# Will this change to a Trainium2 kernel pass its check?

The kernel runs 3 model parts in a row (beit, dsv2, gptneo) on the 8 cores of one Trainium2 chip. It is written with Tile and Bass and kept as a source tree under src/, which a build step joins into one file. The check builds it, runs it in the instruction-level simulator with the race detector on, and compares the outputs with a reference. The source before the change passes.

## The change

~~~diff
--- a/src/beit/finish.py
+++ b/src/beit/finish.py
@@ -1,26 +1,48 @@
 from concourse import mybir
 from src.common.consts import first_column
-from src.common.norms import inv_sqrt
 ALU = mybir.AluOpType
-def run(nc, arena, c, t):
+ACT = mybir.ActivationFunctionType
+SUM = (1, 2, 4, 5)
+def run(nc, arena, c, t, s):
     ls = first_column("beit_ls_m")
-    y = arena.bank(1)
-    for r in range(8):
-        nc.tensor.matmul(y, c.eye[:], t.yall[:, r, :, :], start=r == 0, stop=r == 7)
-    for k in range(8):
-        nc.vector.scalar_tensor_tensor(t.y0T[:, 0, k, :], y[:, k * 64:(k + 1) * 64], c.cols_a[:, ls + k:ls + k + 1],
-                                       t.x1bT[:, k, :], ALU.mult, ALU.add)
-    nc.vector.tensor_tensor(t.sq[:], t.y0T[:, 0, :, :].rearrange("p k t -> p (k t)"),
-                            t.y0T[:, 0, :, :].rearrange("p k t -> p (k t)"), ALU.mult)
-    nc.gpsimd.tensor_copy(t.y0T[:, 1, :, :], t.y0T[:, 0, :, :])
-    ss = arena.bank(2, 64)
-    for k in range(8):
-        nc.tensor.matmul(ss, c.ones[:], t.sq[:, k * 64:(k + 1) * 64], start=k == 0, stop=k == 7)
-    inv_sqrt(nc, t.rinv[:], ss, c.eps6[:], 1.0 / 1024)
-    nc.vector.tensor_tensor(t.h0T[:, :, :], t.y0T[:, 0, :, :], t.rinv[:, :].unsqueeze(1).broadcast_to([128, 8, 64]), ALU.mult)
-def natural(nc, arena, c, t):
+    ss = arena.bank(6, 64)
+    for p in range(4):
+        y, part = arena.bank(SUM[p], 128), getattr(t, f"yall{p}")
+        for r in range(8):
+            mm = nc.tensor.matmul(y, c.eye[:], part[:, r, :, :], start=r == 0, stop=r == 7)
+        mm.then_inc(s.pe, 1)
+        nc.vector.wait_ge(s.pe, p + 1 if p == 0 else 2 * p)
+        for k in (2 * p, 2 * p + 1):
+            last = nc.vector.scalar_tensor_tensor(t.y0T[:, 0, k, :], y[:, (k % 2) * 64:(k % 2 + 1) * 64], c.cols_a[:, ls + k:ls + k + 1],
+                                                  t.x1bT[:, k, :], ALU.mult, ALU.add)
+        last.then_inc(s.dve, 1)
+        nc.vector.wait_ge(s.dve, 2 * p + 1)
+        own = t.y0T[:, 0, 2 * p:2 * p + 2, :].rearrange("p k t -> p (k t)")
+        nc.vector.tensor_tensor(t.sq[:, p * 128:(p + 1) * 128], own, own, ALU.mult).then_inc(s.dve, 1)
+        if p:
+            squares(nc, c, t, s, ss, p - 1)
+    squares(nc, c, t, s, ss, 3)
+    nc.gpsimd.wait_ge(s.dve, 7)
+    nc.gpsimd.tensor_copy(t.y0T[:, 1, :, :], t.y0T[:, 0, :, :]).then_inc(s.pool, 1)
+    nc.scalar.wait_ge(s.pe, 8)
+    nc.scalar.activation(t.rinv[:], ss, ACT.Ln, bias=c.eps6[:], scale=1.0 / 1024).then_inc(s.act, 1)
+    nc.scalar.wait_ge(s.act, 1)
+    nc.scalar.activation(t.rinv[:], t.rinv[:], ACT.Exp, scale=-0.5).then_inc(s.act, 1)
+    nc.vector.wait_ge(s.act, 2)
+    nc.vector.tensor_tensor(t.h0T[:, :, :], t.y0T[:, 0, :, :], t.rinv[:, :].unsqueeze(1).broadcast_to([128, 8, 64]),
+                            ALU.mult).then_inc(s.dve, 1)
+    return 8, 2, 9, 1
+def squares(nc, c, t, s, ss, p):
+    nc.tensor.wait_ge(s.dve, 2 * p + 2)
+    for k in (2 * p, 2 * p + 1):
+        mm = nc.tensor.matmul(ss, c.ones[:], t.sq[:, k * 64:(k + 1) * 64], start=k == 0, stop=k == 7)
+    mm.then_inc(s.pe, 1)
+def natural(nc, arena, c, t, s):
     tp = arena.bank16(3)
     for k in range(8):
-        nc.tensor.transpose(tp[0:64, k * 128:(k + 1) * 128], t.y0T[:, 0, k, :], c.eye[:])
-    nc.vector.tensor_copy(t.y0[:], tp[0:64, :])
+        turn = nc.tensor.transpose(tp[0:64, k * 128:(k + 1) * 128], t.y0T[:, 0, k, :], c.eye[:])
+    turn.then_inc(s.pe, 1)
+    nc.vector.wait_ge(s.pe, 1)
+    nc.vector.tensor_copy(t.y0[:], tp[0:64, :]).then_inc(s.dve, 1)
+    return 1, 0, 1, 0
 
--- a/src/beit/mlp.py
+++ b/src/beit/mlp.py
@@ -1,22 +1,38 @@
 from concourse import mybir
+from src.beit.loads import WDN, WUP
 from src.common.consts import first_column
+from src.common.sems import RING
 ACT = mybir.ActivationFunctionType
-def up(nc, arena, c, t):
+UP, DOWN = (1, 2, 4, 5), (0, 3, 6, 7)
+def up(nc, arena, c, t, s):
     b = first_column("beit_b_up")
+    nc.tensor.wait_ge(s.ring[WUP % RING], 16 * (WUP // RING + 1))
+    for k in range(4):
+        for m in range(4):
+            nc.tensor.matmul(arena.bank(UP[m]), t.wup[:, k, m * 128:(m + 1) * 128], t.hall0[:, :, k, :], start=k == 0, stop=False)
     for m in range(4):
-        for k in range(8):
-            nc.tensor.matmul(arena.bank(1 + m), t.wup[:, k, m * 128:(m + 1) * 128], t.hall[:, :, k, :],
-                             start=k == 0, stop=k == 7)
-        nc.scalar.activation(t.hid[:, m, :], arena.bank(1 + m), ACT.Gelu_apprx_tanh, bias=c.cols_a[:, b + m:b + m + 1],
-                             scale=1.0)
-def down(nc, arena, t):
+        for k in range(4):
+            mm = nc.tensor.matmul(arena.bank(UP[m]), t.wup[:, 4 + k, m * 128:(m + 1) * 128], t.hall1[:, :, k, :], start=False, stop=k == 3)
+        mm.then_inc(s.pe, 1)
+        nc.scalar.wait_ge(s.pe, m + 1)
+        nc.scalar.activation(t.hid[:, m, :], arena.bank(UP[m]), ACT.Gelu_apprx_tanh, bias=c.cols_a[:, b + m:b + m + 1],
+                             scale=1.0).then_inc(s.act, 1)
+    return 4, 4, 0, 0
+def down(nc, arena, t, s, at):
+    pe, act, dve, pool = at
+    nc.tensor.wait_ge(s.ring[WDN % RING], 16 * (WDN // RING + 1))
     for f in range(8):
-        out = arena.bank((5, 6, 7, 0)[f % 4])
+        out = arena.bank(DOWN[f % 4])
+        if f >= 4:
+            nc.tensor.wait_ge((s.dve, s.act)[f % 2], (dve, act)[f % 2] + f // 2 - 1)
         for k in range(4):
-            nc.tensor.matmul(out, t.wdn[:, k, f * 128:(f + 1) * 128], t.hid[:, k, :], start=k == 0, stop=k == 3)
-        dst, src = t.ysrc[:, :, f, :], out.rearrange("p (s t) -> p s t", s=8)
-        if f % 2:
-            nc.scalar.copy(dst, src)
-        else:
-            nc.vector.tensor_copy(dst, src)
+            if f == 0:
+                nc.tensor.wait_ge(s.act, act - 3 + k)
+            mm = nc.tensor.matmul(out, t.wdn[:, k, f * 128:(f + 1) * 128], t.hid[:, k, :], start=k == 0, stop=k == 3)
+        mm.then_inc(s.pe, 1)
+        dst, src = getattr(t, f"ysrc{f // 2}")[:, :, f % 2, :], out.rearrange("p (s t) -> p s t", s=8)
+        engine = (nc.vector, nc.scalar)[f % 2]
+        engine.wait_ge(s.pe, pe + f + 1)
+        (nc.scalar.copy if f % 2 else nc.vector.tensor_copy)(dst, src).then_inc((s.dve, s.act)[f % 2], 1)
+    return pe + 8, act + 4, dve + 4, pool
 
--- a/src/beit/out_proj.py
+++ b/src/beit/out_proj.py
@@ -1,39 +1,75 @@
 import concourse.bass as bass
 from concourse import mybir
+from src.beit.loads import WO
 from src.common.consts import first_column
-from src.common.norms import inv_sqrt, row_stats
+from src.common.sems import RING
 ALU = mybir.AluOpType
 ACT = mybir.ActivationFunctionType
-def load(nc, t, ins, pid):
-    nc.scalar.dma_start(t.bob[:], ins["beit_b_o"][:].partition_broadcast(64))
-    nc.scalar.dma_start(t.xown[:], ins["beit_x"][bass.ds(pid * 64, 64), :])
-def residual(nc, t, ins):
-    nc.scalar.dma_start(t.lsa[:], ins["beit_ls_a"][:].partition_broadcast(64))
-    nc.gpsimd.tensor_tensor(t.xres[:], t.bob[:], t.lsa[:], ALU.mult)
-    nc.gpsimd.tensor_tensor(t.xres[:], t.xres[:], t.xown[:], ALU.add)
-def run(nc, arena, c, t):
+def load(nc, t, ins):
+    pid = nc.gpsimd.partition_id()
+    nc.gpsimd.dma_start(t.bob[:], ins["beit_b_o"][:].partition_broadcast(64))
+    nc.gpsimd.dma_start(t.lsa[:], ins["beit_ls_a"][:].partition_broadcast(64))
+    nc.gpsimd.dma_start(t.xown[:], ins["beit_x"][bass.ds(pid * 64, 64), :])
+def residual(nc, c, t, s):
+    bd, ls = first_column("beit_b_down"), first_column("beit_ls_m")
+    nc.gpsimd.tensor_tensor(t.xres[:], t.bob[:], t.lsa[:], ALU.mult).then_inc(s.pool, 1)
+    nc.gpsimd.wait_ge(s.pool, 1)
+    nc.gpsimd.tensor_tensor(t.xres[:], t.xres[:], t.xown[:], ALU.add).then_inc(s.pool, 1)
+    nc.gpsimd.tensor_tensor(t.bls[:], c.cols_a[:, bd:bd + 8], c.cols_a[:, ls:ls + 8], ALU.mult).then_inc(s.pool, 1)
+    return 0, 0, 0, 3
+def project(nc, arena, t, s):
+    nc.tensor.wait_ge(s.ring[WO % RING], 16 * (WO // RING + 1))
+    for n in range(2):
+        out, cols = arena.bank(5 + n, rows=64), slice(n * 512, (n + 1) * 512)
+        for k in range(8):
+            mm = nc.tensor.matmul(out, t.mixr[:, k, :], t.wo[:, k, cols], start=k == 0, stop=k == 7)
+        mm.then_inc(s.pe, 1)
+        nc.vector.wait_ge(s.pe, n + 1)
+        nc.vector.tensor_tensor(t.x1[:, cols], out, t.lsa[:, cols], ALU.mult).then_inc(s.dve, 1)
+        nc.vector.wait_ge(s.dve, 3 * n + 1)
+        nc.vector.tensor_tensor(t.x1[:, cols], t.x1[:, cols], t.xres[:, cols], ALU.add).then_inc(s.dve, 1)
+        nc.vector.wait_ge(s.dve, 3 * n + 2)
+        nc.vector.bn_stats(t.stats[0:64, 0, n, :], t.x1[:, cols]).then_inc(s.dve, 1)
+    return 2, 0, 6, 0
+def norm(nc, arena, c, t, s, at):
+    pe, act, dve, pool = at
     g, b = first_column("beit_g_m"), first_column("beit_b_m")
-    bd, ls = first_column("beit_b_down"), first_column("beit_ls_m")
-    for n in range(2):
-        out = arena.bank(5 + n, rows=64)
-        for k in range(8):
-            nc.tensor.matmul(out, t.mixr[:, k, :], t.wo[:, k, n * 512:(n + 1) * 512], start=k == 0, stop=k == 7)
+    nc.vector.wait_ge(s.dve, dve)
+    nc.vector.bn_aggr(t.aggr[0:64, 0, :], t.stats[0:64, 0, :, :]).then_inc(s.dve, 1)
+    mean, rstd = t.aggr[0:64, 0, 0:1], t.small[0:64, 0:1]
+    nc.scalar.wait_ge(s.dve, dve + 1)
+    nc.scalar.activation(rstd, t.aggr[0:64, 0, 1:2], ACT.Ln, bias=c.eps6[0:64, :]).then_inc(s.act, 1)
+    nc.scalar.wait_ge(s.act, act + 1)
+    nc.scalar.activation(rstd, rstd, ACT.Exp, scale=-0.5).then_inc(s.act, 1)
+    nc.vector.wait_ge(s.act, act + 2)
+    for n, bank, hs in ((0, 7, t.hs0), (1, 3, t.hs1)):
         cols = slice(n * 512, (n + 1) * 512)
-        nc.vector.tensor_tensor(t.x1[:, cols], out, t.lsa[:, cols], ALU.mult)
-        nc.vector.tensor_tensor(t.x1[:, cols], t.x1[:, cols], t.xres[:, cols], ALU.add)
-    row_stats(nc, t.stats[0:64, 0, :, :], t.aggr[0:64, 0, :], t.x1[:])
-    inv_sqrt(nc, t.small[0:64, 0:1], t.aggr[0:64, 0, 1:2], c.eps6[0:64, :])
-    nc.vector.tensor_scalar(t.hn[:], t.x1[:], t.aggr[0:64, 0, 0:1], t.small[0:64, 0:1], ALU.subtract, ALU.mult)
-    tp = arena.bank16(7)
-    for k in range(8):
-        nc.tensor.transpose(tp[:, k * 64:(k + 1) * 64], t.hn[:, k * 128:(k + 1) * 128], c.eye[0:64, 0:64])
-    for k in range(8):
-        nc.vector.tensor_scalar(t.hs[:, k, :], tp[:, k * 64:(k + 1) * 64], c.cols_a[:, g + k:g + k + 1],
-                                c.cols_a[:, b + k:b + k + 1], ALU.mult, ALU.add)
-    nc.vector.tensor_tensor(t.bls[:], c.cols_a[:, bd:bd + 8], c.cols_a[:, ls:ls + 8], ALU.mult)
+        nc.vector.tensor_scalar(t.hn[:, cols], t.x1[:, cols], mean, rstd, ALU.subtract, ALU.mult).then_inc(s.dve, 1)
+        nc.tensor.wait_ge(s.dve, dve + 2 + n)
+        tp = arena.bank16(bank)
+        for k in range(4):
+            at_k = n * 512 + k * 128
+            turn = nc.tensor.transpose(tp[:, k * 64:(k + 1) * 64], t.hn[:, at_k:at_k + 128], c.eye[0:64, 0:64])
+        turn.then_inc(s.pe, 1)
+    for n, bank, hs in ((0, 7, t.hs0), (1, 3, t.hs1)):
+        tp = arena.bank16(bank)
+        (nc.scalar, nc.vector)[n].wait_ge(s.pe, pe + 1 + n)
+        for k in range(4):
+            src, gain, bias = tp[:, k * 64:(k + 1) * 64], c.cols_a[:, g + n * 4 + k:g + n * 4 + k + 1], c.cols_a[:, b + n * 4 + k:b + n * 4 + k + 1]
+            if n:
+                last = nc.vector.tensor_scalar(hs[:, k, :], src, gain, bias, ALU.mult, ALU.add)
+            else:
+                last = nc.scalar.activation(hs[:, k, :], src, ACT.Identity, bias=bias, scale=gain)
+        last.then_inc((s.act, s.dve)[n], 1)
+    return pe + 2, act + 3, dve + 4, pool
+def turn_residual(nc, arena, c, t, s, at):
+    pe, act, dve, pool = at
     xt = arena.bank(0)
     for k in range(8):
-        nc.tensor.transpose(xt[:, k * 64:(k + 1) * 64], t.x1[:, k * 128:(k + 1) * 128], c.eye32[0:64, 0:64])
-    for k in range(8):
-        nc.scalar.activation(t.x1bT[:, k, :], xt[:, k * 64:(k + 1) * 64], ACT.Identity, bias=t.bls[:, k:k + 1], scale=1.0)
+        turn = nc.tensor.transpose(xt[:, k * 64:(k + 1) * 64], t.x1[:, k * 128:(k + 1) * 128], c.eye32[0:64, 0:64])
+    turn.then_inc(s.pe, 1)
+    nc.vector.wait_ge(s.pe, pe + 1)
+    nc.vector.tensor_tensor(t.x1bT[:], xt.rearrange("p (k t) -> p k t", k=8), t.bls[:].unsqueeze(2).broadcast_to([128, 8, 64]),
+                            ALU.add).then_inc(s.dve, 1)
+    return pe + 1, act, dve + 1, pool
 
--- a/src/beit/plan.py
+++ b/src/beit/plan.py
@@ -18,16 +18,24 @@
     "beit.p": ("act", 0, [128, 3, 512], BF16),
     "beit.x1": ("down", 16384, [64, 1024], F32),
     "beit.hn": ("down", 20480, [64, 1024], BF16),
-    "beit.lsa": ("up", 4096, [64, 1024], BF16),
     "beit.bob": ("up", 0, [64, 1024], BF16),
     "beit.xown": ("up", 2048, [64, 1024], BF16),
+    "beit.lsa": ("up", 4096, [64, 1024], BF16),
     "beit.xres": ("up", 6144, [64, 1024], F32),
-    "beit.mixr": ("act", 7168, [128, 8, 64], BF16),
-    "beit.hs": ("act", 8192, [128, 8, 64], BF16),
+    "beit.hs0": ("act", 8192, [128, 4, 64], BF16),
+    "beit.hs1": ("act", 8704, [128, 4, 64], BF16),
     "beit.x1bT": ("act", 9216, [128, 8, 64], F32),
-    "beit.hall": ("down", 0, [128, 8, 8, 64], BF16),
-    "beit.ysrc": ("down", 8192, [128, 8, 8, 64], BF16),
-    "beit.yall": ("down", 16384, [128, 8, 8, 64], BF16),
+    "beit.hall0": ("up", 10240, [128, 8, 4, 64], BF16),
+    "beit.hall1": ("up", 14336, [128, 8, 4, 64], BF16),
+    "beit.yall0": ("up", 18432, [128, 8, 2, 64], BF16),
+    "beit.yall1": ("up", 20480, [128, 8, 2, 64], BF16),
+    "beit.yall2": ("up", 22528, [128, 8, 2, 64], BF16),
+    "beit.yall3": ("up", 24576, [128, 8, 2, 64], BF16),
+    "beit.mixr": ("up", 26624, [128, 8, 64], BF16),
+    "beit.ysrc0": ("down", 8192, [128, 8, 2, 64], BF16),
+    "beit.ysrc1": ("down", 10240, [128, 8, 2, 64], BF16),
+    "beit.ysrc2": ("down", 12288, [128, 8, 2, 64], BF16),
+    "beit.ysrc3": ("down", 14336, [128, 8, 2, 64], BF16),
     "beit.hid": ("down", 24576, [128, 4, 512], BF16),
     "beit.y0T": ("act", 11264, [128, 2, 8, 64], BF16),
     "beit.h0T": ("act", 8192, [128, 8, 64], BF16),
--- a/src/common/exchange.py
+++ b/src/common/exchange.py
@@ -1,5 +1,11 @@
 CORES = 8
 EVERY = [list(range(CORES))]
+def gather(cc, n, dst, src, pattern="R p c -> S p R c"):
+    inc = cc.remote_dma_broadcast_einops(dst, src, remote_sem=cc.sems[n], repeat=pattern)
+    cc.wait_inc(cc.sems[n], inc, acquire=[dst])
+def scatter(cc, n, dst, src, pattern="R p S c -> S p R c"):
+    inc = cc.remote_dma_broadcast_einops(dst, src, remote_sem=cc.sems[n], rearrange=pattern)
+    cc.wait_inc(cc.sems[n], inc, acquire=[dst])
 def exchange(tc, dst, src, **pattern):
     with tc.collective(replica_groups=EVERY, shared_outs=[dst], sems=1) as cc:
         inc = cc.remote_dma_broadcast_einops(dst, src, remote_sem=cc.sems[0], **pattern)
--- a/src/schedule.py
+++ b/src/schedule.py
@@ -27,7 +27,7 @@
 from src.gptneo import qkv as g_qkv
 from src.gptneo import weights as g_weights
 from src.common.arena import BF16, Arena, Names
-from src.common.exchange import exchange
+from src.common.exchange import EVERY, exchange, gather, scatter
 from src.common.sems import Sems, settle
 def run(tc, ins, outs):
     nc = tc.nc
@@ -36,7 +36,7 @@
     pid = nc.partition_id()
     consts.build(nc, c)
     s = Sems(tc)
-    t = beit(tc, nc, arena, c, s, ins, outs, pid)
+    t = beit(tc, nc, arena, c, s, ins, outs)
     d = dsv2(tc, nc, arena, c, ins, outs, pid, t)
     gptneo(tc, nc, arena, c, ins, outs, d)
 def gptneo(tc, nc, arena, c, ins, outs, d):
@@ -82,7 +82,7 @@
     exchange(tc, rows[:, :].rearrange("(a p) c -> p a c", p=128), d.y1n[:], repeat="R p a c -> S p a (R c)")
     nc.sync.dma_start(outs[1][:, :], rows[:, :])
     return d
-def beit(tc, nc, arena, c, s, ins, outs, pid):
+def beit(tc, nc, arena, c, s, ins, outs):
     t = Names(arena, b_plan.TABLE)
     nc.scalar.preload_act_table_set("natural_log_exp_and_others")
     loads = b_loads.loads(t, ins)
@@ -91,23 +91,54 @@
         nc.sync.nop().then_inc(s.sp, 1)
     consts.load_columns(nc, arena, c, ins, "a", 7)
     b_attention.load(nc, t, ins)
-    b_out.load(nc, t, ins, pid)
+    b_out.load(nc, t, ins)
+    land = [t.mixr, t.hall0, t.hall1, t.yall0, t.yall1, t.yall2, t.yall3]
+    with tc.collective(replica_groups=EVERY, shared_outs=[x[:] for x in land], sems=7) as cc:
+        done = {}
+        with tc.tile_critical(name="beit_res", done=done):
+            at = b_out.residual(nc, c, t, s)
+            settle(done, s, at, [t.xres, t.bob, t.lsa, t.xown, t.bls, c.cols_a])
+        done = {}
+        with tc.tile_critical(name="beit_in", done=done):
+            at = b_norm.run(nc, arena, c, t, s)
+            at = b_qkv.run(nc, arena, c, t, s, at)
+            at = b_attention.run(nc, arena, c, t, s, at)
+            settle(done, s, at, [t.x, t.h, t.hT, t.stats, t.aggr, t.small, t.wq, t.wk, t.wv, t.qT, t.kT, t.v, t.p, t.pt, t.mixT, t.hank,
+                                 c.eye, c.flip, c.cols_a, c.eps6, *arena.banks])
+        scatter(cc, 0, t.mixr[:], t.mixT[:], "R p (S c) -> S p R c")
+        done = {}
+        with tc.tile_critical(name="beit_out", done=done):
+            at = b_out.project(nc, arena, t, s)
+            at = b_out.norm(nc, arena, c, t, s, at)
+            done[(s.act, at[1])] = [t.hs0[:]]
+            done[(s.dve, at[2])] = [t.hs1[:]]
+            at = b_out.turn_residual(nc, arena, c, t, s, at)
+            settle(done, s, at, [t.mixr, t.wo, t.lsa, t.xres, t.x1, t.stats, t.aggr, t.small, t.hn, t.x1bT, t.bls,
+                                 c.eye, c.eye32, c.cols_a, c.eps6, *[arena.banks[i] for i in (0, 3, 5, 6, 7)]])
+        for p in range(2):
+            gather(cc, 1 + p, getattr(t, f"hall{p}")[:].rearrange("p r k c -> p r (k c)"),
+                   getattr(t, f"hs{p}")[:].rearrange("p k c -> p (k c)"))
+        done = {}
+        with tc.tile_critical(name="beit_mlp", done=done):
+            at = b_mlp.up(nc, arena, c, t, s)
+            at = b_mlp.down(nc, arena, t, s, at)
+            for p in range(4):
+                done.setdefault((s.dve, at[2] - 3 + p), []).append(getattr(t, f"ysrc{p}")[:])
+                done.setdefault((s.act, at[1] - 3 + p), []).append(getattr(t, f"ysrc{p}")[:])
+            settle(done, s, at, [t.hall0, t.hall1, t.wup, t.wdn, t.hid, c.cols_a, *arena.banks])
+        for p in range(4):
+            scatter(cc, 3 + p, getattr(t, f"yall{p}")[:].rearrange("p r k c -> p r (k c)"),
+                    getattr(t, f"ysrc{p}")[:].rearrange("p s k c -> p s (k c)"))
+        nc.scalar.preload_act_table_set("natural_log_exp_and_others")
+        done = {}
+        with tc.tile_critical(name="beit_end", done=done):
+            at = b_finish.run(nc, arena, c, t, s)
+            settle(done, s, at, [t.yall0, t.yall1, t.yall2, t.yall3, t.y0T, t.x1bT, t.sq, t.rinv, t.h0T, c.eye, c.ones, c.cols_a, c.eps6,
+                                 *[arena.banks[i] for i in (1, 2, 4, 5, 6)]])
     done = {}
-    with tc.tile_critical(name="beit_in", done=done):
-        at = b_norm.run(nc, arena, c, t, s)
-        at = b_qkv.run(nc, arena, c, t, s, at)
-        at = b_attention.run(nc, arena, c, t, s, at)
-        settle(done, s, at, [t.x, t.h, t.hT, t.stats, t.aggr, t.small, t.wq, t.wk, t.wv, t.qT, t.kT, t.v, t.p, t.pt, t.mixT, t.hank,
-                             c.eye, c.flip, c.cols_a, c.eps6, *arena.banks])
-    b_out.residual(nc, t, ins)
-    exchange(tc, t.mixr[:], t.mixT[:], rearrange="R p (S c) -> S p R c")
-    b_out.run(nc, arena, c, t)
-    exchange(tc, t.hall[:].rearrange("p r k c -> p r (k c)"), t.hs[:].rearrange("p k c -> p (k c)"), repeat="R p c -> S p R c")
-    b_mlp.up(nc, arena, c, t)
-    b_mlp.down(nc, arena, t)
-    exchange(tc, t.yall[:].rearrange("p r k c -> p r (k c)"), t.ysrc[:].rearrange("p s k c -> p s (k c)"), rearrange="R p S c -> S p R c")
-    b_finish.run(nc, arena, c, t)
-    b_finish.natural(nc, arena, c, t)
+    with tc.tile_critical(name="beit_rows", done=done):
+        at = b_finish.natural(nc, arena, c, t, s)
+        settle(done, s, at, [t.y0T, t.y0, c.eye, arena.banks[3]])
     rows = nc.dram_tensor("y0_rows", [512, 1024], BF16)
     exchange(tc, rows[:, :], t.y0[:], repeat="R p c -> S (R p) c")
     nc.sync.dma_start(outs[0][:, :], rows[:, :])
~~~

## Review

The diff makes src/beit/mlp.py and src/beit/out_proj.py import WDN, WUP and WO from src.beit.loads and wait on s.ring[W % RING] for 16 * (W // RING + 1). This read of src/beit/loads.py asks which index, ring slot and queue each weight load has, and what the loads wait for before they write.

~~~text
$ cat -n src/beit/loads.py | sed -n '1,60p'
1	X, WQ, WK, WV, WO, WUP, WDN = 0, 4, 5, 6, 7, 8, 9
2	END = 10
3	def tiles(ap):
4	    return ap.rearrange("(k p) n -> p k n", p=128)
5	def loads(t, ins):
6	    x = [(t.x[:, i, :], ins["beit_x"][i * 128:(i + 1) * 128, :]) for i in range(4)]
7	    w = (("wq", "w_q"), ("wk", "w_k"), ("wv", "w_v"), ("wo", "w_o"), ("wup", "w_up"), ("wdn", "w_down"))
8	    return x + [(getattr(t, a)[:], tiles(ins["beit_" + b][:, :])) for a, b in w]
9	def tensors(t):
10	    return [t.x, t.wq, t.wk, t.wv, t.wo, t.wup, t.wdn]
~~~

The lines gave indices WO 7, WUP 8 and WDN 9 among ten loads, but did not show the ring slot, the queue or any wait. From RING, s.ring and settle in the diff, this grep asks where over src/ the ring is defined and incremented, who streams the loads, and where settle and Sems are written.

~~~text
$ grep -rnE 'RING|\.ring|def settle|class Sems|stream|b_loads|s\.sp\b|END\b' src
src/schedule.py:10:from src.beit import loads as b_loads
src/schedule.py:11:from src.common import consts, stream
src/schedule.py:88:    loads = b_loads.loads(t, ins)
src/schedule.py:89:    with tc.tile_critical(name="beit_loads", done={(s.sp, 1): [x[:] for x in b_loads.tensors(t)]}):
src/schedule.py:90:        stream.issue(nc, s, loads, 0, b_loads.END)
src/schedule.py:91:        nc.sync.nop().then_inc(s.sp, 1)
src/common/arena.py:4:BASE, END = 16640, 229344
src/common/arena.py:15:assert all(a + n <= END - BASE for a, n in REGIONS.values())
src/common/arena.py:19:        slab = nc.alloc_sbuf_tensor("arena", [P, END - BASE - 64], mybir.dt.uint8)
src/common/stream.py:1:from src.common.sems import RING
src/common/stream.py:5:        if n >= RING:
src/common/stream.py:6:            nc.sync.wait_ge(s.ring[n % RING], 16 * (n // RING))
src/common/stream.py:7:        nc.sync.dma_start(dst, src).then_inc(s.ring[n % RING], 16)
src/common/sems.py:1:RING = 24
src/common/sems.py:2:class Sems:
src/common/sems.py:5:        self.ring = [tc.alloc_semaphore(f"ring{i}") for i in range(RING)]
src/common/sems.py:6:def settle(done, s, at, tensors):
src/beit/norm_in.py:4:from src.common.sems import RING
src/beit/norm_in.py:11:        nc.vector.wait_ge(s.ring[(X + i) % RING], 16 * ((X + i) // RING + 1))
src/beit/loads.py:2:END = 10
src/beit/qkv.py:6:from src.common.sems import RING
src/beit/qkv.py:18:        nc.tensor.wait_ge(s.ring[n % RING], 16 * (n // RING + 1))
src/beit/qkv.py:31:    nc.tensor.wait_ge(s.ring[WV % RING], 16 * (WV // RING + 1))
~~~

The grep gave RING = 24 and one increment of 16 per load in src/common/stream.py, so loads 7, 8 and 9 have slots 7, 8 and 9 and the waited value is 16. It points to Sems and settle in src/common/sems.py. This read asks whether the counts start again at zero in each critical block and what settle promises for each tensor.

~~~text
$ cat -n src/common/sems.py | sed -n '1,40p'
1	RING = 24
2	class Sems:
3	    def __init__(self, tc):
4	        self.pe, self.act, self.dve, self.pool, self.sp = (tc.alloc_semaphore(n) for n in ("pe", "act", "dve", "pool", "sp"))
5	        self.ring = [tc.alloc_semaphore(f"ring{i}") for i in range(RING)]
6	def settle(done, s, at, tensors):
7	    for sem, value in zip((s.pe, s.act, s.dve, s.pool), at):
8	        if value:
9	            done.setdefault((sem, value), []).extend(x[:] for x in tensors)
~~~

The earlier grep named src/common/arena.py with REGIONS, BASE and END, while the plan hunk moves hall, yall and mixr to offsets in the region up. This read asks how table offsets become bytes, how large each region is, and how arena.bank and arena.bank16 divide the banks.

~~~text
$ cat -n src/common/arena.py | sed -n '1,60p'
1	from concourse import mybir
2	BF16, F32 = mybir.dt.bfloat16, mybir.dt.float32
3	P = 128
4	BASE, END = 16640, 229344
5	REGIONS = {
6	    "const": (0, 10240),
7	    "gate": (10240, 28160),
8	    "up": (38400, 28160),
9	    "down": (66560, 28672),
10	    "attn": (95232, 29696),
11	    "raw": (124928, 30720),
12	    "early": (155648, 42496),
13	    "act": (198144, 14560),
14	}
15	assert all(a + n <= END - BASE for a, n in REGIONS.values())
16	class Arena:
17	    def __init__(self, nc):
18	        self.nc = nc
19	        slab = nc.alloc_sbuf_tensor("arena", [P, END - BASE - 64], mybir.dt.uint8)
20	        assert slab is not None
21	        self.banks = [nc.alloc_psum_tensor(f"bank{i}", [P, 512], F32) for i in range(8)]
22	    def place(self, name, region, at, shape, dtype=BF16):
23	        first, room = REGIONS[region]
24	        size = (2 if dtype == BF16 else 4)
25	        for n in shape[1:]:
26	            size *= n
27	        assert at % 32 == 0 and at + size <= room, f"{name}: {at} + {size} bytes in {region} of {room}"
28	        return self.nc.alloc_sbuf_tensor_at(name, list(shape), dtype, offset=BASE + first + at)
29	    def bank(self, i, cols=512, rows=P):
30	        return self.banks[i][0:rows, 0:cols]
31	    def bank16(self, i):
32	        return self.banks[i][:, :].bitcast(BF16)
33	class Names:
34	    def __init__(self, arena, table):
35	        for name, (region, at, shape, dtype) in table.items():
36	            setattr(self, name.split(".")[1], arena.place(name, region, at, shape, dtype))
~~~

The plan hunk of the diff prints only part of the table, from beit.p to beit.h0T. This read of src/beit/plan.py asks which other tiles lie in the regions up, down and act, with which byte ranges, so that the new offsets of hall0, hall1, yall0 to yall3 and mixr can be compared with them.

~~~text
$ cat -n src/beit/plan.py | sed -n '1,60p'
1	from src.common.arena import BF16, F32
2	TABLE = {
3	    "beit.wq": ("early", 0, [128, 8, 128], BF16),
4	    "beit.wk": ("early", 2048, [128, 8, 128], BF16),
5	    "beit.wv": ("early", 4096, [128, 8, 128], BF16),
6	    "beit.wo": ("early", 6144, [128, 8, 1024], BF16),
7	    "beit.wup": ("early", 22528, [128, 8, 512], BF16),
8	    "beit.wdn": ("early", 30720, [128, 4, 1024], BF16),
9	    "beit.hank": ("early", 38912, [128, 2, 896], BF16),
10	    "beit.x": ("down", 0, [128, 4, 1024], BF16),
11	    "beit.h": ("down", 8192, [128, 4, 1024], BF16),
12	    "beit.hT": ("down", 16384, [128, 8, 512], BF16),
13	    "beit.qT": ("down", 24576, [128, 512], BF16),
14	    "beit.kT": ("down", 25600, [128, 512], BF16),
15	    "beit.v": ("down", 26624, [128, 4, 128], BF16),
16	    "beit.mixT": ("down", 27648, [128, 512], BF16),
17	    "beit.pt": ("down", 8192, [128, 2, 4, 512], BF16),
18	    "beit.p": ("act", 0, [128, 3, 512], BF16),
19	    "beit.x1": ("down", 16384, [64, 1024], F32),
20	    "beit.hn": ("down", 20480, [64, 1024], BF16),
21	    "beit.lsa": ("up", 4096, [64, 1024], BF16),
22	    "beit.bob": ("up", 0, [64, 1024], BF16),
23	    "beit.xown": ("up", 2048, [64, 1024], BF16),
24	    "beit.xres": ("up", 6144, [64, 1024], F32),
25	    "beit.mixr": ("act", 7168, [128, 8, 64], BF16),
26	    "beit.hs": ("act", 8192, [128, 8, 64], BF16),
27	    "beit.x1bT": ("act", 9216, [128, 8, 64], F32),
28	    "beit.hall": ("down", 0, [128, 8, 8, 64], BF16),
29	    "beit.ysrc": ("down", 8192, [128, 8, 8, 64], BF16),
30	    "beit.yall": ("down", 16384, [128, 8, 8, 64], BF16),
31	    "beit.hid": ("down", 24576, [128, 4, 512], BF16),
32	    "beit.y0T": ("act", 11264, [128, 2, 8, 64], BF16),
33	    "beit.h0T": ("act", 8192, [128, 8, 64], BF16),
34	    "beit.y0": ("act", 0, [64, 1024], BF16),
35	    "beit.sq": ("act", 2048, [128, 512], BF16),
36	    "beit.rinv": ("act", 13312, [128, 64], F32),
37	    "beit.stats": ("act", 13568, [128, 4, 2, 6], F32),
38	    "beit.aggr": ("act", 13760, [128, 4, 2], F32),
39	    "beit.small": ("act", 13824, [128, 64], F32),
40	    "beit.bls": ("act", 14080, [128, 8], F32),
41	}
~~~

The files showed that settle names only s.pe, s.act, s.dve and s.pool, that up takes 28160 bytes and mixr at 26624 ends at 27648, and that hid shares bytes with mixT in down. Nothing yet shows a reset of counts between blocks. This grep from tc.tile_critical and tc.collective asks where the library defines both.

~~~text
$ grep -rnE 'tile_critical|def collective|def wait_inc|shared_outs|critical.*(sem|clear|reset)' lib/concourse
(library or docs, not printed)
~~~

The grep placed tile_critical at line 849 of lib/concourse/tile_rust.pyi, with comments that name it at lines 673 and 829, and did not show the collective's definition. This read asks whether named semaphores return to zero between blocks, whether two blocks without a common tensor may overlap in time, and what done does to readers of listed and unlisted tensors.

~~~text
$ cat -n lib/concourse/tile_rust.pyi | sed -n '838,917p'
(library or docs, not printed)
~~~

The stub lines gave only the signature of tile_critical and did not show reset, overlap or what done does, so all three stay open. From that done argument and the multi-semaphore collective of the diff, this grep in docs asks what the pages say of done lists, semaphore clearing, and how long a collective holds its shared_outs.

~~~text
$ grep -rnE 'done=|done\[|tile_critical.*(zero|clear|count|reset|semaphore)|shared_outs|acquire=|wait_inc' docs
(library or docs, not printed)
~~~

The grep pointed to docs/trainium-docs/programming-models/02-tile.md, lines 118 to 160, where done counts start from each section's entry, so sections may share a semaphore; overlap of sections stays open. This read asks what the page demands of shared semaphores, tensors left out of done, and unawaited section DMAs on s.ring.

~~~text
$ cat -n docs/trainium-docs/programming-models/02-tile.md | sed -n '135,170p'
(library or docs, not printed)
~~~

The page showed that the entry count of a semaphore listed in done is added to the body's own wait_ge, that an increment of it is held back while the section before still has counts to make on it, and that Tile takes tensors placed by alloc_sbuf_tensor_at with overlapping bytes and differing names for aliases (a hand-built SBTensorHandle is none) and orders accesses to them, except between two instructions of the same body. Open are other users of region up beside the landing tiles, uses of s.pool that beit_res may disturb, and readers of the removed hall, yall, ysrc or hs. Which src/ lines name them?

~~~text
$ grep -rnE '\("up",|s\.pool|t\.(hall|yall|ysrc|hs)\b|b_out\.|b_finish\.|alloc_sbuf_tensor|tile_pool' src
src/schedule.py:94:    b_out.load(nc, t, ins, pid)
src/schedule.py:102:    b_out.residual(nc, t, ins)
src/schedule.py:104:    b_out.run(nc, arena, c, t)
src/schedule.py:105:    exchange(tc, t.hall[:].rearrange("p r k c -> p r (k c)"), t.hs[:].rearrange("p k c -> p (k c)"), repeat="R p c -> S p R c")
src/schedule.py:108:    exchange(tc, t.yall[:].rearrange("p r k c -> p r (k c)"), t.ysrc[:].rearrange("p s k c -> p s (k c)"), rearrange="R p S c -> S p R c")
src/schedule.py:109:    b_finish.run(nc, arena, c, t)
src/schedule.py:110:    b_finish.natural(nc, arena, c, t)
src/common/arena.py:19:        slab = nc.alloc_sbuf_tensor("arena", [P, END - BASE - 64], mybir.dt.uint8)
src/common/arena.py:28:        return self.nc.alloc_sbuf_tensor_at(name, list(shape), dtype, offset=BASE + first + at)
src/common/sems.py:7:    for sem, value in zip((s.pe, s.act, s.dve, s.pool), at):
src/beit/norm_in.py:20:        centre, sem = (nc.vector, s.dve) if i == 3 else (nc.gpsimd, s.pool)
src/beit/mlp.py:8:            nc.tensor.matmul(arena.bank(1 + m), t.wup[:, k, m * 128:(m + 1) * 128], t.hall[:, :, k, :],
src/beit/mlp.py:17:        dst, src = t.ysrc[:, :, f, :], out.rearrange("p (s t) -> p s t", s=8)
src/beit/plan.py:21:    "beit.lsa": ("up", 4096, [64, 1024], BF16),
src/beit/plan.py:22:    "beit.bob": ("up", 0, [64, 1024], BF16),
src/beit/plan.py:23:    "beit.xown": ("up", 2048, [64, 1024], BF16),
src/beit/plan.py:24:    "beit.xres": ("up", 6144, [64, 1024], F32),
src/beit/plan.py:26:    "beit.hs": ("act", 8192, [128, 8, 64], BF16),
src/beit/plan.py:28:    "beit.hall": ("down", 0, [128, 8, 8, 64], BF16),
src/beit/plan.py:29:    "beit.ysrc": ("down", 8192, [128, 8, 8, 64], BF16),
src/beit/plan.py:30:    "beit.yall": ("down", 16384, [128, 8, 8, 64], BF16),
src/beit/finish.py:9:        nc.tensor.matmul(y, c.eye[:], t.yall[:, r, :, :], start=r == 0, stop=r == 7)
src/beit/out_proj.py:31:        nc.vector.tensor_scalar(t.hs[:, k, :], tp[:, k * 64:(k + 1) * 64], c.cols_a[:, g + k:g + k + 1],
src/dsv2/experts.py:24:            nc.scalar.copy(t.ysrc[:, m // 2, 1, :], out)
src/dsv2/experts.py:26:            nc.vector.tensor_copy(t.ysrc[:, m // 2, 0, :], out)
src/dsv2/plan.py:10:    "dsv2.wu": ("up", 0, [128, 16, 880], BF16),
src/dsv2/finish.py:7:            nc.tensor.matmul(out, c.eye[:], t.yall[:, r, m, :], start=r == 0, stop=r == 7)
~~~

The matches showed dsv2.wu at up 0, [128, 16, 880] BF16, over the landing tiles, s.pool in src/beit/norm_in.py line 20, and hs, hall, yall and ysrc of beit only in rewritten files. With beit_res ahead on s.pool and GpSimd, this read asks what norm_in increments, who waits on it and how ring loads gate it.

~~~text
$ cat -n src/beit/norm_in.py | sed -n '1,50p'
1	from concourse import mybir
2	from src.beit.loads import X
3	from src.common.consts import first_column
4	from src.common.sems import RING
5	ALU = mybir.AluOpType
6	ACT = mybir.ActivationFunctionType
7	ON_ACT = (2, 3, 6, 7)
8	def run(nc, arena, c, t, s):
9	    g, b = first_column("beit_g_a"), first_column("beit_b_a")
10	    for i in range(4):
11	        nc.vector.wait_ge(s.ring[(X + i) % RING], 16 * ((X + i) // RING + 1))
12	        nc.vector.bn_stats(t.stats[:, i, 0, :], t.x[:, i, 0:512])
13	        nc.vector.bn_stats(t.stats[:, i, 1, :], t.x[:, i, 512:1024]).then_inc(s.dve, 1)
14	        nc.vector.wait_ge(s.dve, 2 * i + 1)
15	        nc.vector.bn_aggr(t.aggr[:, i, :], t.stats[:, i, :, :]).then_inc(s.dve, 1)
16	        nc.scalar.wait_ge(s.dve, 2 * i + 2)
17	        nc.scalar.activation(t.small[:, i:i + 1], t.aggr[:, i, 1:2], ACT.Ln, bias=c.eps6[:]).then_inc(s.act, 1)
18	        nc.scalar.wait_ge(s.act, 2 * i + 1)
19	        nc.scalar.activation(t.small[:, i:i + 1], t.small[:, i:i + 1], ACT.Exp, scale=-0.5).then_inc(s.act, 1)
20	        centre, sem = (nc.vector, s.dve) if i == 3 else (nc.gpsimd, s.pool)
21	        centre.wait_ge(s.act, 2 * i + 2)
22	        centre.tensor_scalar(t.h[:, i, :], t.x[:, i, :], t.aggr[:, i, 0:1], t.small[:, i:i + 1],
23	                             ALU.subtract, ALU.mult).then_inc(sem, 1)
24	        nc.tensor.wait_ge(sem, 9 if i == 3 else i + 1)
25	        for k in range(8):
26	            out = arena.bank16(k // 2)[:, (k % 2) * 512 + i * 128:(k % 2) * 512 + (i + 1) * 128]
27	            turn = nc.tensor.transpose(out, t.h[:, i, k * 128:(k + 1) * 128], c.eye[:])
28	            if i == 3 and k % 2:
29	                turn.then_inc(s.pe, 1)
30	    for k in range(8):
31	        src = arena.bank16(k // 2)[:, (k % 2) * 512:(k % 2 + 1) * 512]
32	        gain, bias = c.cols_a[:, g + k:g + k + 1], c.cols_a[:, b + k:b + k + 1]
33	        if k in ON_ACT:
34	            nc.scalar.wait_ge(s.pe, 1 + k // 2)
35	            nc.scalar.activation(t.hT[:, k, :], src, ACT.Identity, bias=bias, scale=gain).then_inc(s.act, 1)
36	        else:
37	            nc.vector.wait_ge(s.pe, 1 + k // 2)
38	            nc.vector.tensor_scalar(t.hT[:, k, :], src, gain, bias, ALU.mult, ALU.add).then_inc(s.dve, 1)
39	    return 4, 12, 13, 3
~~~

The lines showed PE waiting for s.pool i + 1 for i below 3, counts that GpSimd adds at line 23; in the diff beit_res is traced before beit_in. Open: inside one collective hid (down 24576) overwrites mixT (27648), and h0T (act 8192) overwrites hs0 and hs1, while those were send sources. Lines 319 and 329 of 02-tile.md, found by the docs grep, speak of sends. What orders source reuse and landing?

~~~text
$ cat -n docs/trainium-docs/programming-models/02-tile.md | sed -n '312,352p'
(library or docs, not printed)
~~~

The page did not show what ends a send inside a collective, so the local completion for hid over mixT and h0T over hs0 and hs1 stays open as documented behaviour, and is weighed through the data chain of the diff. Counts, bytes and weight waits were worked through on printed lines. The question for the check: does any order fail?

## Verdict

1. The change puts three BEiT exchanges (mixr, hall, yall) into one collective with seven semaphores, splits hall, hs, yall and ysrc, and replaces Tile's waits by explicit counts in tile_critical blocks.
2. Bytes: hall0 starts at up 10240, after xres ends at 6144 + 4096; mixr ends at 26624 + 1024 = 27648, inside 28160. dsv2.wu covers up; by the page, Tile orders accesses to such differently named tensors of alloc_sbuf_tensor_at with overlapping bytes, except between two instructions of the same body.
3. s.pool: beit_res adds 3 before norm_in.py line 23 increments and line 24 waits. By the page, the entry count of a semaphore listed in done is added to the section's own wait_ge, and an increment of it is held back while the section before still has counts to make on it; other cores' increments are not. Closed.
4. Weights: loads.py gives WO, WUP, WDN 7, 8, 9; stream.py line 7 adds 16 per slot, RING is 24, so the waits for 16 are exact.
5. finish: PE counts are y0 1, y1 2, squares 3, y2 4, squares 5, y3 6, squares 7 and 8. DVE waits 1, 2, 4, 6 match; squares wait for DVE 2, 4, 6, 8. No cycle. The mlp bank reuse waits and the hs and ysrc done values also match.
6. Heaviest risk: hid (down 24576 to 28672) overwrites mixT (27648), a send source; h0T overwrites hs0 and hs1. The next exchange's arrivals from each core depend on the earlier data having arrived, which likely orders this. The library's send completion was not read, so it stays open.
7. Collective entry and exit, also unread, are weighed as likely sound. Outcome: likely passes.

Forecast: passes.

## The check

~~~text
tile_stack_beit_dsv2_gptneo.py: 36 modules, 1103 lines
Relative error of output 0 in the simulator: 3.508e-03
Relative error of output 1 in the simulator: 6.215e-03
Relative error of output 2 in the simulator: 6.606e-03
1 passed
~~~

## What the pass rests on

The check passed with relative errors of 3.508e-03, 6.215e-03 and 6.606e-03, so the orders held. The scatter of each ysrc rests on two done keys, one of DVE and one of Activation. This grep asks where the simulator's messages for a stale read and for RaceCondition are written, to tell which could name an early send.

~~~text
$ grep -rnE 'potentially conflicting|RaceCondition|def .*check_uninit|uninitialized' lib/concourse
(library or docs, not printed)
~~~

The grep showed RaceCondition declared in race_detector.pyi and a switch for uninitialized reads in bass_interp_rust.pyi, but not which check would meet an early send first. The patch drops the Activation key of ysrc0 to ysrc3 and keeps the DVE key. Does the send of a tile then outrun the copy of its odd column block?

In beit_mlp the two column blocks of each ysrc tile are written by different engines: DVE copies even f and Activation copies odd f. The done entry under s.act is what makes each scatter wait for the odd block; settle does not list ysrc. Without that entry a scatter waits for the DVE value alone, although PE produces the odd block after the even one, so the send likely reads ysrc while Activation still writes it, and the kernel should fail with a race or with a read of old bytes.

~~~diff
--- a/src/schedule.py
+++ b/src/schedule.py
@@ -124,7 +124,6 @@
             at = b_mlp.down(nc, arena, t, s, at)
             for p in range(4):
                 done.setdefault((s.dve, at[2] - 3 + p), []).append(getattr(t, f"ysrc{p}")[:])
-                done.setdefault((s.act, at[1] - 3 + p), []).append(getattr(t, f"ysrc{p}")[:])
             settle(done, s, at, [t.hall0, t.hall1, t.wup, t.wdn, t.hid, c.cols_a, *arena.banks])
         for p in range(4):
             scatter(cc, 3 + p, getattr(t, f"yall{p}")[:].rearrange("p r k c -> p r (k c)"),
~~~

The build succeeds and the simulator stops with a RaceCondition between an Activation write of a ysrc tile and the remote DMA that reads it; a stale-byte read report is the less likely outcome.

~~~text
tile_stack_beit_dsv2_gptneo.py: 36 modules, 1102 lines
E   concourse.bass_interp.WorkerFailure: Worker process crashed during simulation: 1 (exit code 1), 2 (exit code 1), 3 (exit code 1), 4 (exit code 1), 5 (exit code 1), 6 (exit code 1), 7 (exit code 1), 8 (exit code 1)
E   Worker 1 raised RuntimeError: Attempt to read data for sbuf tensor timed_kernel/beit.ysrc0_156 (id: 51) accessed memory that's potentially conflicting with
E     - timed_kernel/beit.pt_138 (debug: Some(OpDebugInfo(OpDebugInfoData { op_name: None, tensorizer_id: None, filename: Some("tile_stack_beit_dsv2_gptneo.py"), lineno: Some(31), bass_funcname: Some("common_arena__Arena.place"), kernel_name: Some("test_tile_stack_beit_dsv2_gptneo:timed_kernel"), 
E    [len(self.mem_ids) = 133]
E   caused by RuntimeError: in instruction I-735: OpDebugInfo(OpDebugInfoData { op_name: None, tensorizer_id: None, filename: Some("tile_stack_beit_dsv2_gptneo.py"), lineno: Some(47), bass_funcname: Some("common_exchange__scatter"), kernel_name: Some("test_tile_stack_beit_dsv2_gptneo:timed_kernel"), 
E   (The other workers' errors are in this exception's `raised`, and on stderr.)
1 failed
~~~

## Why

In src/beit/mlp.py, DVE copies even f and Activation odd f into each of ysrc0 to ysrc3. In src/schedule.py, done lists each tile under s.dve and s.act, and the settle call of beit_mlp names no ysrc. By 02-tile.md, several done keys of one tile all have to be reached before it counts as finished. With both keys the check passed. With the s.act key alone removed, worker 1's scatter read ysrc0 and met bytes last written through beit.pt, also placed at down 8192. The message names ysrc0 and no columns, so ysrc1 to ysrc3, the other counts and the bank reuse are not isolated. In these runs, listing the ysrc tiles, written by two engines, under one engine's count failed, and listing them under both passed; the source before the change listed no ysrc in done.

Read before the verdict: src/beit/loads.py:1-60, src/common/sems.py:1-40, src/common/arena.py:1-60, src/beit/plan.py:1-60, lib/concourse/tile_rust.pyi:838-917, docs/trainium-docs/programming-models/02-tile.md:135-170, src/beit/norm_in.py:1-50, docs/trainium-docs/programming-models/02-tile.md:312-352.
